# Will this change to a Trainium2 kernel pass its check?

The kernel runs 3 model parts in a row (qwen306, citri, f5) on the 8 cores of one Trainium2 chip. It is written with Tile and Bass and kept as a source tree under src/, which a build step joins into one file. The check builds it, runs it in the instruction-level simulator with the race detector on, and compares the outputs with a reference. The source before the change passes.

## The change

~~~diff
--- a/src/citri/taps.py
+++ b/src/citri/taps.py
@@ -17,7 +17,7 @@
     ctx.kept[f"citri{b}"] = dict(cols=cols, w_sq=w_sq, w_ex=w_ex, b_sq_in=b_sq)
 def vectors(ctx, b):
     nc, const, w = ctx.nc, ctx.arena.const, ctx.kept[f"citri{b}"]
-    w["cols"].turn(7)
+    w["cols"].turn(3)
     for n in NAMES:
         w[n] = w["cols"][f"citri_{n}{b}"]
     w["half_ls"] = const(f"half_ls{b}", [P, KD], F32)
@@ -27,14 +27,14 @@
         nc.vector.tensor_copy(w[n + "_bf"], w[n])
     w["squeezed"] = const(f"squeezed{b}", [SQ + 1, 1], BF16)
     nc.vector.memset(w["squeezed"], 1.0)
-def matrices(ctx, b):
-    g, w, n = ctx.nc.gpsimd, ctx.kept[f"citri{b}"], 6
-    w["diag"] = ctx.sb(f"taps_diag{b}", [P, TAPS * KD, P], BF16, plan.DIAG + 7680 * b)
+PIECES = 5
+def matrix(ctx, b, i):
+    w, n = ctx.kept[f"citri{b}"], TAPS * KD // PIECES
+    if i == 0:
+        w["diag"] = ctx.sb(f"taps_diag{b}", [P, TAPS * KD, P], BF16, plan.DIAG + 7680 * b)
     ident = ctx.kept["ident"].unsqueeze(1).to_broadcast([P, n, P])
-    def build(i):
-        taps = w["taps"][:, i : i + n].unsqueeze(2).to_broadcast([P, n, P])
-        return lambda: g.tensor_tensor(w["diag"][:, i : i + n, :], ident, taps, ALU.mult)
-    return [build(i) for i in range(0, TAPS * KD, n)]
+    taps = w["taps"][:, n * i : n * i + n].unsqueeze(2).to_broadcast([P, n, P])
+    ctx.nc.gpsimd.tensor_tensor(w["diag"][:, n * i : n * i + n, :], ident, taps, ALU.mult)
 def biases(ctx, b):
     nc, const, w = ctx.nc, ctx.arena.const, ctx.kept[f"citri{b}"]
     up = [ctx.stream.take(f"cup{b}_{j}") for j in range(3)]
--- a/src/f5/mod.py
+++ b/src/f5/mod.py
@@ -9,7 +9,7 @@
     ctx.kept["f5_cols"] = Columns(ctx, "f5", [f"f5_{n}" for n in NAMES], plan.ROWS)
 def vectors(ctx):
     cols = ctx.kept["f5_cols"]
-    cols.turn(7)
+    cols.turn(3)
     ctx.kept["f5"] = {n: cols[f"f5_{n}"] for n in NAMES}
 def loads(ctx):
     return row_blocks("mod", ctx.ins["f5_w_mod"], 4)
--- a/src/qwen/attention.py
+++ b/src/qwen/attention.py
@@ -63,6 +63,6 @@
             exchange.scatter(self.ctx, self.recv[h], send)
     def steps(self, fill):
         stages = [(2, self.normalize), (0, self.scores), (0, self.shift), (1, self.exponents), (2, self.turn)]
-        stages += [(2, self.evacuate), (3, self.mix), (3, self.store)]
+        stages += [(3, self.evacuate), (5, self.store), (4, self.mix)]
         return pipeline.Pipeline(HEADS * TT, stages, fill)
 
--- a/src/qwen/config.py
+++ b/src/qwen/config.py
@@ -6,5 +6,4 @@
 FRONT, CITRI, HALO = 48, 80, 4
 SPLIT = 384
 OWN = FRONT + CITRI + 2 * HALO
-XCOLS = T + HALO
 
--- a/src/qwen/load.py
+++ b/src/qwen/load.py
@@ -1,4 +1,4 @@
-from src.common.base import ALU, BF16, P
+from src.common.base import ALU, BF16, F32, P
 from src.common.vectors import Columns
 from src.qwen import plan
 from src.qwen.config import HD, KD, TT
@@ -11,11 +11,13 @@
     kept["x"] = []
     for i in range(2):
         tile_of_x(ctx, i, nc.scalar)
-    w = ctx.sb("wqkv", [P, KD, 512], BF16, plan.WQKV)
-    for name, lo, hi in (("q", 0, 256), ("k", 256, 384), ("v", 384, 512)):
-        src = ins[f"qwen306_w_{name}"][:, :].rearrange("(k p) n -> p k n", p=P)
-        nc.sync.dma_start(out=w[:, :, lo:hi], in_=src)
-    kept["vec"] = Columns(ctx, "qwen", ["qwen306_g_a", "qwen306_g_m"], plan.PROB, nc.gpsimd)
+    w = ctx.sb("wqkv", [P, KD * 512], BF16, plan.WQKV)
+    for name, lo, cols in (("q", 0, 256), ("k", 256, 128), ("v", 384, 128)):
+        src = ins[f"qwen306_w_{name}"][:, :].rearrange("(p k) n -> p (k n)", p=P)
+        nc.sync.dma_start(out=w[:, KD * lo : KD * (lo + cols)], in_=src)
+    g_a = ctx.sb("g_a_in", [P, KD], BF16, plan.PROB)
+    nc.gpsimd.dma_start(out=g_a, in_=ins["qwen306_g_a"][:].rearrange("(p k) -> p k", p=P))
+    kept["vec"] = Columns(ctx, "qwen", ["qwen306_g_m"], plan.PROB + 32, nc.gpsimd)
     raw = ctx.sb("trig_raw", [P, 2, TT, HD // 2], BF16, plan.RAW)
     gains = ctx.sb("trig_gain", [P, 2, HD], BF16, plan.RAW + 2048)
     for i, name in enumerate(("qn", "kn")):
@@ -26,11 +28,15 @@
         tile_of_x(ctx, i, nc.sync)
     cos = ctx.sb("cos", [P, TT, 3, HD], BF16, plan.TABLES)
     sin = ctx.sb("sin", [P, TT, 3, HD], BF16, plan.TABLES + 6144)
-    kept.update(wqkv=w, trig_raw=raw, trig_gain=gains, cos=cos, sin=sin)
+    kept.update(wqkv=w, g_a_in=g_a, trig_raw=raw, trig_gain=gains, cos=cos, sin=sin)
 def gain_rows(ctx):
-    w, g = ctx.kept["wqkv"], ctx.kept["vec"]["qwen306_g_a"]
-    for k in range(KD):
-        ctx.nc.vector.tensor_scalar(w[:, k, :], w[:, k, :], g[:, k : k + 1], None, ALU.mult)
+    nc, w, const = ctx.nc, ctx.kept["wqkv"], ctx.arena.const
+    g = const("g_a", [P, KD], F32)
+    nc.vector.tensor_copy(g, ctx.kept["g_a_in"])
+    parts = [w[:, KD * lo : KD * hi].rearrange("p (k n) -> p k n", k=KD) for lo, hi in ((0, 256), (256, 384), (384, 512))]
+    for part in parts:
+        nc.vector.tensor_tensor(part, part, g.unsqueeze(2).to_broadcast(list(part.shape)), ALU.mult)
+    ctx.kept["w_qkv"] = parts
 def tables(ctx, tiles):
     raw, gains, cos, sin = (ctx.kept[n] for n in ("trig_raw", "trig_gain", "cos", "sin"))
     half, n_tiles = HD // 2, tiles.stop - tiles.start
--- a/src/qwen/plan.py
+++ b/src/qwen/plan.py
@@ -4,6 +4,7 @@
 TABLES = WQKV + 8192
 RAW = TABLES + 2 * 6144
 XT = WORK
+OWN_ROWS = XT
 QKT = XT + 16512
 VALS = QKT + 6144
 MIXS = VALS + 2048
--- a/src/qwen/qkv.py
+++ b/src/qwen/qkv.py
@@ -1,13 +1,12 @@
 from src.common import norms, pipeline, turn
 from src.common.base import ACT, ALU, AX, BF16, F32, P, ds
 from src.qwen import plan
-from src.qwen.config import CITRI, EPS, FRONT, HALO, HD, KD, OWN, SCALE, SPLIT, T, TT, XCOLS
+from src.qwen.config import CITRI, EPS, FRONT, HALO, HD, KD, OWN, SCALE, SPLIT, T, TT
 LO, HI = slice(0, HD // 2), slice(HD // 2, HD)
 class Qkv:
     def __init__(self, ctx):
-        self.ctx, nc = ctx, ctx.nc
-        self.xT = ctx.sb("xT", [P, KD, XCOLS + 4], BF16, plan.XT)
-        nc.gpsimd.memset(self.xT[:, :, T:], 0.0)
+        self.ctx = ctx
+        self.xT = ctx.sb("xT", [P, KD, T], BF16, plan.XT)
         self.qkT = ctx.sb("qkT", [P, 3, T], BF16, plan.QKT)
         self.vals = ctx.sb("vals", [P, TT, HD], BF16, plan.VALS)
         self.small = ctx.sb("qk_small", [P, TT, 12], F32, plan.SMALL)
@@ -15,7 +14,7 @@
     def turn_x(self, i):
         t = self.banks["x", i] = self.ctx.bank(f"xturn{i}", [P, KD, P], BF16, i % 2)
         x = self.ctx.kept["x"][i]
-        turn.blocks(self.ctx, t, [x[:, P * k : P * k + P] for k in range(KD)])
+        turn.blocks(self.ctx, t, [x[:, k::KD] for k in range(KD)])
     def evacuate_x(self, i):
         turn.split(self.ctx, self.xT[:, :, P * i : P * i + P], self.banks.pop(("x", i)), 4)
     def square_x(self, i):
@@ -28,9 +27,9 @@
         norms.rsqrt_by_pow(self.ctx, s[:, 3:4], s[:, 1:2])
     def matmuls(self, i):
         ps = self.banks["qkv", i] = self.ctx.bank(f"qkv{i}", [P, 4 * HD], F32, 2 + i % 2)
-        w = self.ctx.kept["wqkv"]
-        for k in range(KD):
-            self.ctx.nc.tensor.matmul(ps, self.xT[:, k, P * i : P * i + P], w[:, k, :], start=k == 0, stop=k == KD - 1)
+        for cols, w in zip((slice(0, 256), slice(256, 384), slice(384, 512)), self.ctx.kept["w_qkv"]):
+            for k in range(KD):
+                self.ctx.nc.tensor.matmul(ps[:, cols], self.xT[:, k, P * i : P * i + P], w[:, k, :], start=k == 0, stop=k == KD - 1)
     def copy_out(self, i):
         nc, ps = self.ctx.nc, self.banks.pop(("qkv", i))
         at = plan.TEMP + (i % plan.TEMP_BUFS) * plan.TEMP_BUF
@@ -70,14 +69,25 @@
         stages = [(4, self.scale), (0, self.turn_x), (1, self.matmuls), (4, self.turn_qk), (2, self.copy_out)]
         stages += [(0, self.evacuate_x), (0, self.square_x), (1, self.x_factor), (2, self.sums)]
         stages += [(2, self.qk_factors), (2, self.rope), (5, self.evacuate_qk)]
-        self.ctx.kept.update(qkT=self.qkT, vals=self.vals, xT=self.xT)
+        self.ctx.kept.update(qkT=self.qkT, vals=self.vals)
         pipeline.run(TT, stages, fill)
+def load_own(ctx):
+    nc, x, me, rows = ctx.nc, ctx.ins["qwen306_x"], ctx.kept["pid_sync"], []
+    for i, (first, n) in enumerate(((me * FRONT, FRONT), (me * CITRI + SPLIT - HALO, CITRI + HALO), (me % 7 * CITRI + SPLIT + CITRI, HALO))):
+        at = plan.OWN_ROWS + 2048 * min(i, 1)
+        if i < 2:
+            tile = ctx.sb(f"x_own{i}", [FRONT, KD * P] if i == 0 else [CITRI + 2 * HALO, KD * P], BF16, at)
+            rows.append(tile)
+        part = tile[:n] if i < 2 else tile[CITRI + HALO :]
+        nc.sync.dma_start(out=part, in_=x[ds(first, n), :])
+    ctx.kept["x_own"] = rows
 def keep_own(ctx):
-    g, xT, me = ctx.nc.gpsimd, ctx.kept["xT"], ctx.kept["pid"]
-    own = ctx.sb("xres", [P, KD, OWN], BF16, plan.XRES)
-    g.tensor_copy(own[:, :, :FRONT], xT[:, :, ds(me * FRONT, FRONT)])
-    g.tensor_copy(own[:, :, FRONT:], xT[:, :, ds(me * CITRI + (SPLIT - HALO), CITRI + 2 * HALO)])
-    left = own[:, :, FRONT : FRONT + HALO]
-    g.tensor_scalar(left, left, ctx.kept["not_first"], None, ALU.mult)
+    nc, own = ctx.nc, ctx.sb("xres", [P, KD, OWN], BF16, plan.XRES)
+    for b, (cols, rows) in enumerate(zip((slice(0, FRONT), slice(FRONT, OWN)), ctx.kept["x_own"])):
+        t = ctx.bank(f"own_turned{b}", [P, KD, rows.shape[0]], BF16, 4 + b)
+        turn.blocks(ctx, t, [rows[:, P * k : P * k + P] for k in range(KD)])
+        nc.scalar.copy(own[:, :, cols], t)
+    for cols, flag in ((slice(FRONT, FRONT + HALO), "not_first"), (slice(OWN - HALO, OWN), "not_last")):
+        nc.vector.tensor_scalar(own[:, :, cols], own[:, :, cols], ctx.kept[flag], None, ALU.mult)
     ctx.kept["xres"] = own
 
--- a/src/schedule.py
+++ b/src/schedule.py
@@ -24,35 +24,38 @@
     arena.close()
 def start(ctx):
     kept = ctx.kept
+    kept["pid_sync"] = ctx.nc.sync.partition_id()
     kept["to_first"] = exchange.ToFirst(ctx)
     consts.first(ctx)
     load.start(ctx)
     consts.build(ctx)
     act.use(ctx, act.EXP)
-    ctx.stream.add(oproj.loads(ctx) + mod.loads(ctx) + mlp.loads(ctx))
+    hidden = mlp.loads(ctx)
+    ctx.stream.add(oproj.loads(ctx) + hidden[:2] + mod.loads(ctx) + hidden[2:])
     ctx.stream.add(citri_ffn.loads(ctx, 0) + citri_ffn.loads(ctx, 1) + prepare.loads(ctx))
     ctx.stream.add(f5_oproj.loads(ctx) + f5_ffn.loads(ctx))
     for b in range(2):
         taps.load(ctx, b)
     mod.load(ctx)
     ctx.stream.start(8)
+    load.gain_rows(ctx)
     kept["vec"].turn(7)
-    load.gain_rows(ctx)
     load.tables(ctx, slice(0, 4))
     consts.flags(ctx)
 def qwen(ctx):
     heads, att = qkv.Qkv(ctx), attention.Attention(ctx)
-    vectors = [lambda: taps.vectors(ctx, 0), lambda: taps.vectors(ctx, 1), lambda: mod.vectors(ctx), lambda: mod.condition(ctx)]
-    steps = att.steps(spread(vectors, 9, 2))
+    steps = att.steps({})
     heads.run(merge({0: [lambda: load.tables(ctx, slice(4, 8))]}, spread([steps.step] * 4, 9)))
-    qkv.keep_own(ctx)
+    qkv.load_own(ctx)
     ctx.stream.start(RING_SLOTS)
     steps.run()
+    qkv.keep_own(ctx)
     prepare.load(ctx)
     oproj.run(ctx, att.recv)
-    build = taps.matrices(ctx, 0) + taps.matrices(ctx, 1)
-    late = {1: [lambda: mod.run(ctx)], 20: [lambda: prepare.widen(ctx)], 22: [lambda: mod.columns(ctx)]}
-    mlp.Mlp(ctx).run(merge(spread(build, 3), late), {1: [lambda: prepare.tables(ctx)]})
+    vectors = [lambda: taps.vectors(ctx, 0), lambda: taps.vectors(ctx, 1), lambda: mod.vectors(ctx), lambda: mod.condition(ctx)]
+    build = [lambda i=i, b=b: taps.matrix(ctx, b, i) for b in range(2) for i in range(taps.PIECES)]
+    late = {5: [lambda: mod.run(ctx)], 20: [lambda: prepare.widen(ctx)], 22: [lambda: mod.columns(ctx)]}
+    mlp.Mlp(ctx).run(merge(spread(vectors, 1), late, spread(build, 7)), {1: [lambda: prepare.tables(ctx)]})
 def citri(ctx):
     def first_wait():
         for work in taps.biases(ctx, 1):
~~~

## Review

The diff moves taps.vectors, mod.vectors and mod.condition from the attention's fill into the MLP's, where the taps matrices already were, and changes turn(7) to turn(3) in taps and mod. The first look follows the fill call in the diff: which PSUM banks does the MLP itself hold while the moved vectors run?

~~~text
$ cat -n src/qwen/mlp.py | sed -n '1,80p'
1	from src.common import pipeline
2	from src.common.base import ACT, ALU, BF16, F32, P
3	from src.common.stream import column_blocks, row_blocks
4	from src.qwen import oproj, plan
5	from src.qwen.config import FT, KD, OWN
6	GROUPS = ((6, 7, 0), (1, 2, 3), (4, 5))
7	def loads(ctx):
8	    gate, up = (column_blocks(f"q{n}", ctx.ins[f"qwen306_w_{n}"], 512) for n in ("gate", "up"))
9	    return [x for pair in zip(gate, up) for x in pair] + row_blocks("qdown", ctx.ins["qwen306_w_down"], 4)
10	class Mlp:
11	    def __init__(self, ctx):
12	        self.ctx, self.banks, self.both, self.act = ctx, {}, {}, {}
13	        self.hid = ctx.sb("hid", [P, FT, OWN], BF16, plan.HID)
14	    def matmuls(self, m):
15	        nc, xg, stream, j = self.ctx.nc, self.ctx.kept["xg"], self.ctx.stream, m // 4
16	        ps = self.banks[m] = self.ctx.bank(f"gate_up{m}", [P, 2, OWN], F32, 4 + m % 4)
17	        cols = slice(P * (m % 4), P * (m % 4) + P)
18	        for i, w in enumerate((stream.take(f"qgate{j}"), stream.take(f"qup{j}"))):
19	            for k in range(KD):
20	                nc.tensor.matmul(ps[:, i, :], w[:, k, cols], xg[:, k, :], start=k == 0, stop=k == KD - 1)
21	        if m == 0:
22	            oproj.factor(self.ctx)
23	        if m % 4 == 3:
24	            stream.done(f"qgate{j}")
25	            stream.done(f"qup{j}")
26	    def scale(self, m):
27	        rstd, at = self.ctx.kept["rstd_m"], plan.GATE + plan.GATE_BUF * (m % 4)
28	        both = self.both[m] = self.ctx.sb(f"gate_up_n{m}", [P, 2, OWN], F32, at)
29	        self.ctx.nc.vector.tensor_tensor(both, self.banks.pop(m), rstd.unsqueeze(1).to_broadcast([P, 2, OWN]), ALU.mult)
30	    def activate(self, m):
31	        act = self.act[m] = self.ctx.sb(f"act{m}", [P, OWN], F32, plan.GATE + plan.GATE_BUF * (m % 4) + 1088)
32	        self.ctx.nc.scalar.activation(act, self.both[m][:, 0, :], ACT.Silu)
33	    def multiply(self, m):
34	        self.ctx.nc.vector.tensor_tensor(self.hid[:, m, :], self.act.pop(m), self.both.pop(m)[:, 1, :], ALU.mult)
35	    def down(self, b):
36	        nc, down = self.ctx.nc, [self.ctx.stream.take(f"qdown{j}") for j in range(FT // 4)]
37	        ps = self.banks[b] = self.ctx.bank(f"down{b}", [P, len(GROUPS[b]), OWN], F32, b)
38	        for i, n in enumerate(GROUPS[b]):
39	            for m in range(FT):
40	                lhs = down[m // 4][:, m % 4, P * n : P * n + P]
41	                nc.tensor.matmul(ps[:, i, :], lhs, self.hid[:, m, :], start=m == 0, stop=m == FT - 1)
42	    def add(self, b):
43	        tiles, ps, kept = GROUPS[b], self.banks.pop(b), self.ctx.kept
44	        cuts = [i for i in range(len(tiles)) if i == 0 or tiles[i] != tiles[i - 1] + 1] + [len(tiles)]
45	        for i, j in zip(cuts, cuts[1:]):
46	            sl = slice(tiles[i], tiles[i] + j - i)
47	            self.ctx.nc.vector.tensor_tensor(kept["y0T"][:, sl], ps[:, i:j], kept["x1"][:, sl], ALU.add)
48	    def run(self, fill, fill_down):
49	        stages = [(0, self.matmuls), (1, self.scale), (1, self.activate), (2, self.multiply)]
50	        pipeline.run(FT, stages, fill)
51	        self.ctx.kept["y0T"] = self.ctx.sb("y0T", [P, KD, OWN], BF16, plan.Y0)
52	        pipeline.run(len(GROUPS), [(0, self.down), (1, self.add)], fill_down)
53	        for j in range(FT // 4):
54	            self.ctx.stream.done(f"qdown{j}")
~~~

Line 16 puts gate_up tiles on banks 4 to 7 and line 37 puts down tiles on banks 0 to 2; placement of fill lies in pipeline, not in these lines. The diff sends the moved vectors through Columns.turn, so what bank does turn(3) take, and where do the columns lie before the turn?

~~~text
$ cat -n src/common/vectors.py | sed -n '1,50p'
1	from src.common.base import BF16, F32, P
2	class Columns:
3	    def __init__(self, ctx, name, names, rows_at, queue=None):
4	        n, self.ctx, self.name, self.where, self.cols = 0, ctx, name, {}, None
5	        parts = []
6	        for v in names:
7	            ap = ctx.ins[v]
8	            flat = ap[:] if len(ap.shape) == 1 else ap[:, :].flatten()
9	            count = flat.shape[0] // P
10	            parts.append((flat.rearrange("(k p) -> k p", p=P), n, count))
11	            self.where[v] = slice(n, n + count)
12	            n += count
13	        assert n <= P
14	        self.rows = ctx.sb(name + "_rows", [n, P], BF16, rows_at)
15	        for src, first, count in parts:
16	            (queue or ctx.nc.sync).dma_start(out=self.rows[first : first + count, :], in_=src)
17	    def turn(self, bank):
18	        n = self.rows.shape[0]
19	        turned = self.ctx.bank(self.name + "_turned", [P, n], BF16, bank)
20	        self.ctx.nc.tensor.transpose(turned, self.rows, self.ctx.kept["ident"][:n, :n])
21	        self.cols = self.ctx.arena.const(self.name + "_cols", [P, n], F32)
22	        self.ctx.nc.vector.tensor_copy(self.cols, turned)
23	    def __getitem__(self, v):
24	        return self.cols[:, self.where[v]]
~~~

Line 19 allocates the turned tile on the given bank, so the moved turns land on bank 3 instead of 7; line 14 places the rows in SBUF and the transpose of line 20 reads them there. The diff places OWN_ROWS at XT, g_a_in at PROB and delays the ROWS readers: what other regions of plan overlap those addresses?

~~~text
$ cat -n src/qwen/plan.py | sed -n '1,60p'
1	from src.common.arena import LATE, WORK
2	XIN = LATE
3	WQKV = XIN + 8 * 2048
4	TABLES = WQKV + 8192
5	RAW = TABLES + 2 * 6144
6	XT = WORK
7	QKT = XT + 16512
8	VALS = QKT + 6144
9	MIXS = VALS + 2048
10	MIXR = MIXS + 4352
11	XRES = MIXR + 4352
12	TEMP = XRES + 2176
13	TEMP_BUF, TEMP_BUFS = 4 * 768, 3
14	SMALL = TEMP + TEMP_BUFS * TEMP_BUF
15	PROB = SMALL + 1536
16	PROB_BUFS = 3
17	PT = PROB + PROB_BUFS * 2048
18	PT_BUFS = 3
19	END = PT + PT_BUFS * 2048
20	X1 = QKT
21	XG = X1 + 4352
22	SQ = TEMP
23	HID = SQ + 2176
24	RSTD = HID + 6528
25	GATE = RSTD + 544 + 32
26	GATE_BUF = 3 * 544
27	Y0 = GATE + 4 * GATE_BUF
28	Y0F = GATE
29	Y0C = GATE + 2048
~~~

The diff leans on offsets named plan.ROWS and plan.DIAG in taps and f5, and on PROB and XT here. Which files place tiles through plan offsets, and which of those tiles could meet the rows, the diagonals or the own rows?

~~~text
$ grep -rnE 'plan\.(ROWS|DIAG|PROB|XT|WORK|HID|GATE|Y0|X|R|O|S)|^(ROWS|DIAG|WORK|STREAM|ROWS) *=' src
src/citri/squeeze.py:7:    pool = ctx.sb(f"pool{b}", [P, KD], F32, plan.SMALL)
src/citri/squeeze.py:8:    pool_bf = ctx.sb(f"pool_bf{b}", [P, KD], BF16, plan.SMALL + 32)
src/citri/squeeze.py:29:    t = ctx.sb(f"gate_{b}", [P, KD], F32, plan.SMALL + 64)
src/citri/plan.py:18:DIAG = WORK
src/citri/conv.py:25:    high, low = (ctx.sb(f"minus_mean{i}", [1, width], BF16, plan.RSTD + 192 * i) for i in range(2))
src/citri/conv.py:44:    m = ctx.sb(f"ln_mean_{name}", [P, width], F32, plan.RSTD)
src/citri/conv.py:52:    sq = ctx.sb(f"ln_sq_{name}", [P, KD, width], BF16, plan.SQ)
src/citri/conv.py:56:    rstd = ctx.sb(f"ln_rstd_{name}", [P, width], F32, plan.RSTD + 352)
src/citri/taps.py:32:    w["diag"] = ctx.sb(f"taps_diag{b}", [P, TAPS * KD, P], BF16, plan.DIAG + 7680 * b)
src/citri/ffn.py:11:        self.hid = ctx.sb(f"c_hid{b}", [P, FT, width], BF16, plan.HID)
src/citri/blocks.py:12:    both = ctx.sb(f"c_both{b}", [P, KD, width], F32, plan.XB)
src/citri/blocks.py:36:    cx = convolved(ctx, "both", both, plan.XBB, plan.CX, (2, 3))
src/citri/blocks.py:46:    x1 = ctx.sb("c_x1", [P, KD, OWN], F32, plan.X1)
src/qwen/output.py:7:    for b, (name, col, n, at, row) in enumerate((("front", 0, FRONT, plan.Y0F, 0), ("citri", FRONT + HALO, CITRI, plan.Y0C, SPLIT))):
src/qwen/mlp.py:13:        self.hid = ctx.sb("hid", [P, FT, OWN], BF16, plan.HID)
src/qwen/mlp.py:27:        rstd, at = self.ctx.kept["rstd_m"], plan.GATE + plan.GATE_BUF * (m % 4)
src/qwen/mlp.py:31:        act = self.act[m] = self.ctx.sb(f"act{m}", [P, OWN], F32, plan.GATE + plan.GATE_BUF * (m % 4) + 1088)
src/qwen/mlp.py:51:        self.ctx.kept["y0T"] = self.ctx.sb("y0T", [P, KD, OWN], BF16, plan.Y0)
src/qwen/attention.py:10:        self.small = ctx.sb("att_small", [P, HEADS * TT, 4], F32, plan.SMALL + 512)
src/qwen/attention.py:29:        self.prob[n] = self.ctx.sb(f"p{n}", list(s.shape), BF16, plan.PROB + (n % plan.PROB_BUFS) * 2048)
src/qwen/load.py:6:    tile = ctx.sb(f"x_{i}", [P, KD * P], BF16, plan.XIN + 2048 * i)
src/qwen/load.py:18:    kept["vec"] = Columns(ctx, "qwen", ["qwen306_g_a", "qwen306_g_m"], plan.PROB, nc.gpsimd)
src/qwen/load.py:19:    raw = ctx.sb("trig_raw", [P, 2, TT, HD // 2], BF16, plan.RAW)
src/qwen/load.py:20:    gains = ctx.sb("trig_gain", [P, 2, HD], BF16, plan.RAW + 2048)
src/qwen/qkv.py:9:        self.xT = ctx.sb("xT", [P, KD, XCOLS + 4], BF16, plan.XT)
src/qwen/qkv.py:13:        self.small = ctx.sb("qk_small", [P, TT, 12], F32, plan.SMALL)
src/qwen/qkv.py:77:    own = ctx.sb("xres", [P, KD, OWN], BF16, plan.XRES)
src/qwen/oproj.py:12:    x1 = ctx.sb("x1", [P, KD, OWN], F32, plan.X1)
src/qwen/oproj.py:13:    xg = ctx.sb("xg", [P, KD, OWN], BF16, plan.XG)
src/qwen/oproj.py:14:    sq = ctx.sb("x1_sq", [P, KD, OWN], BF16, plan.SQ)
src/qwen/oproj.py:39:    rstd = ctx.sb("rstd_m", [P, OWN], F32, plan.RSTD)
src/common/arena.py:9:WORK = CONST + CONST_BYTES
src/f5/plan.py:6:ROWS = WORK + 67 * 1024 + 5888 + 2048 + 256
src/f5/mod.py:9:    ctx.kept["f5_cols"] = Columns(ctx, "f5", [f"f5_{n}" for n in NAMES], plan.ROWS)
src/f5/enter.py:36:    xr = ctx.kept["f5_xr"] = ctx.sb("f5_xr", [P, KD, 64], BF16, plan.XR)
src/f5/attention.py:46:        self.small = ctx.sb("f5_att_small", [P, 2 * TT, 4], F32, plan.SMALL)
src/f5/attention.py:57:        self.prob[n] = self.ctx.sb(f"f5_p{n}", [P, T], BF16, plan.PROB + 1024 * (n % 3))
src/f5/ffn.py:12:        self.hid = ctx.sb("f5_hid", [P, FT, OWN], BF16, plan.HID)
src/f5/oproj.py:14:    start = ctx.sb(f"{name}_start", [P, KD, OWN], F32, plan.XB)
src/f5/oproj.py:34:    x1 = gated(ctx, "f5_x1", ps, mod[2], start, F32, plan.X1)
(44 lines in all)
~~~

The hazards are rows held longer (f5 rows at WORK plus 67*1024+5888+2048+256, f5/plan.py line 6) meeting other tiles, bank 3 shared, own rows and diagonals in XT, and stream order waiting on moved takes. The grep printed arena.py line 9, so where do CONST, WORK, LATE and the ring lie?

~~~text
$ cat -n src/common/arena.py | sed -n '1,70p'
1	from contextlib import ExitStack
2	from concourse import mybir
3	BANK = 2048
4	RING_SLOT, RING_SLOTS = 8192, 13
5	RING = 0
6	LATE = RING + 8 * RING_SLOT
7	CONST = RING + RING_SLOT * RING_SLOTS
8	CONST_BYTES = 10240
9	WORK = CONST + CONST_BYTES
10	LIMIT = 192 * 1024
11	def nbytes(shape, dtype):
12	    size = mybir.dt.size(dtype)
13	    for n in shape[1:]:
14	        size *= n
15	    return size
16	class Arena:
17	    def __init__(self, tc):
18	        self.tc, self.stack = tc, ExitStack()
19	        self.sbuf = self.stack.enter_context(tc.sbuf_pool(name="arena", bufs=1))
20	        self.psum = self.stack.enter_context(tc.psum_pool(name="banks", bufs=1))
21	        self.const_at = CONST
22	        self.count = 0
23	    def close(self):
24	        self.stack.close()
25	    def tag(self):
26	        self.count += 1
27	        return f"t{self.count}"
28	    def sb(self, name, shape, dtype, at):
29	        assert at % 32 == 0 and at + nbytes(shape, dtype) <= LIMIT, (name, at)
30	        return self.sbuf.tile(list(shape), dtype, name=name, tag=self.tag(), offset=at)
31	    def const(self, name, shape, dtype):
32	        at = self.const_at
33	        self.const_at += -(-nbytes(shape, dtype) // 32) * 32
34	        assert self.const_at <= CONST + CONST_BYTES, name
35	        return self.sb(name, shape, dtype, at)
36	    def bank(self, name, shape, dtype, bank):
37	        return self.psum.tile(list(shape), dtype, name=name, tag=self.tag(), offset=bank * BANK)
~~~

Lines 5 to 10 give the ring at 0, LATE at 8 slots, WORK at 13*8192+10240=116736 and LIMIT at 196608; overlap waiting is delegated to the pool and is not shown. The diff builds taps matrices from w taps after vectors: where do the taps rows lie, and which tiles and stream takes do taps functions need?

~~~text
$ cat -n src/citri/taps.py | sed -n '1,60p'
1	from src.citri import plan
2	from src.citri.config import FT, KD, SQ, TAPS
3	from src.common.base import ALU, BF16, F32, P
4	from src.common.vectors import Columns
5	NAMES = ("taps", "g_a", "b_a", "b_up", "b_down", "ls")
6	def load(ctx, b):
7	    nc, ins, const = ctx.nc, ctx.ins, ctx.arena.const
8	    at = plan.MISC + 2688 * b
9	    w_sq = ctx.sb(f"w_sq{b}", [P, KD, SQ], BF16, at)
10	    nc.sync.dma_start(out=w_sq, in_=ins[f"citri_w_sq{b}"][:, :].rearrange("(k p) n -> p k n", p=P))
11	    w_ex = ctx.sb(f"w_ex{b}", [SQ + 1, KD * P], BF16, at + 1152)
12	    nc.sync.dma_start(out=w_ex[:SQ, :], in_=ins[f"citri_w_ex{b}"][:, :])
13	    nc.sync.dma_start(out=w_ex[SQ:, :], in_=ins[f"citri_b_ex{b}"][:].unsqueeze(0))
14	    b_sq = const(f"b_sq_in{b}", [SQ, 1], BF16)
15	    nc.sync.dma_start(out=b_sq, in_=ins[f"citri_b_sq{b}"][:].unsqueeze(1))
16	    cols = Columns(ctx, f"citri{b}", [f"citri_{n}{b}" for n in NAMES], plan.MISC + 5376 + 256 * b)
17	    ctx.kept[f"citri{b}"] = dict(cols=cols, w_sq=w_sq, w_ex=w_ex, b_sq_in=b_sq)
18	def vectors(ctx, b):
19	    nc, const, w = ctx.nc, ctx.arena.const, ctx.kept[f"citri{b}"]
20	    w["cols"].turn(7)
21	    for n in NAMES:
22	        w[n] = w["cols"][f"citri_{n}{b}"]
23	    w["half_ls"] = const(f"half_ls{b}", [P, KD], F32)
24	    nc.vector.tensor_scalar(w["half_ls"], w["ls"], 0.5, None, ALU.mult)
25	    for n in ("b_a", "b_down", "g_a", "taps"):
26	        w[n + "_bf"] = const(f"{n}_bf{b}", list(w[n].shape), BF16)
27	        nc.vector.tensor_copy(w[n + "_bf"], w[n])
28	    w["squeezed"] = const(f"squeezed{b}", [SQ + 1, 1], BF16)
29	    nc.vector.memset(w["squeezed"], 1.0)
30	def matrices(ctx, b):
31	    g, w, n = ctx.nc.gpsimd, ctx.kept[f"citri{b}"], 6
32	    w["diag"] = ctx.sb(f"taps_diag{b}", [P, TAPS * KD, P], BF16, plan.DIAG + 7680 * b)
33	    ident = ctx.kept["ident"].unsqueeze(1).to_broadcast([P, n, P])
34	    def build(i):
35	        taps = w["taps"][:, i : i + n].unsqueeze(2).to_broadcast([P, n, P])
36	        return lambda: g.tensor_tensor(w["diag"][:, i : i + n, :], ident, taps, ALU.mult)
37	    return [build(i) for i in range(0, TAPS * KD, n)]
38	def biases(ctx, b):
39	    nc, const, w = ctx.nc, ctx.arena.const, ctx.kept[f"citri{b}"]
40	    up = [ctx.stream.take(f"cup{b}_{j}") for j in range(3)]
41	    ps = ctx.bank(f"c_bias{b}", [P, FT + 1], F32, 7)
42	    def columns(tiles):
43	        for m in tiles:
44	            for k in range(KD):
45	                lhs = up[k // 2][:, k % 2, P * m : P * m + P]
46	                nc.tensor.matmul(ps[:, m : m + 1], lhs, w["b_a_bf"][:, k : k + 1], start=k == 0, stop=k == KD - 1)
47	    def sums():
48	        for k in range(KD):
49	            nc.tensor.matmul(ps[:SQ, FT:], w["w_sq"][:, k, :], w["b_down_bf"][:, k : k + 1], start=k == 0, stop=k == KD - 1)
50	        w["up_bias"] = const(f"up_bias{b}", [P, FT], F32)
51	        nc.vector.tensor_tensor(w["up_bias"], ps[:, :FT], w["b_up"], ALU.add)
52	        w["sq_bias"] = const(f"sq_bias{b}", [SQ, 1], F32)
53	        nc.vector.tensor_tensor(w["sq_bias"], ps[:SQ, FT:], w["b_sq_in"], ALU.add)
54	    return [lambda t=t: columns(range(t, t + 3)) for t in range(0, FT, 3)] + [sums]
~~~

Lines 8 to 16 place taps rows from MISC+5376+256*b, and line 32 the diagonals from DIAG; the value of MISC is not shown. The diff moves mod.vectors and mod.condition into the MLP's fill, and mod.run from key 1 of that fill to key 5: which banks, stream takes, activations and rows do they need?

~~~text
$ cat -n src/f5/mod.py | sed -n '1,60p'
1	from src.common import exchange
2	from src.common.base import ACT, ALU, BF16, F32, P
3	from src.common.stream import row_blocks
4	from src.common.vectors import Columns
5	from src.f5 import plan
6	from src.f5.config import KD
7	NAMES = ("cond", "b_mod", "b_q", "b_k", "b_v", "b_o", "b_up", "b_down")
8	def load(ctx):
9	    ctx.kept["f5_cols"] = Columns(ctx, "f5", [f"f5_{n}" for n in NAMES], plan.ROWS)
10	def vectors(ctx):
11	    cols = ctx.kept["f5_cols"]
12	    cols.turn(7)
13	    ctx.kept["f5"] = {n: cols[f"f5_{n}"] for n in NAMES}
14	def loads(ctx):
15	    return row_blocks("mod", ctx.ins["f5_w_mod"], 4)
16	def condition(ctx):
17	    nc, cond, const = ctx.nc, ctx.kept["f5"]["cond"], ctx.arena.const
18	    t = const("silu_t", [P, KD], F32)
19	    nc.scalar.activation(t, cond, ACT.Tanh, scale=0.5)
20	    nc.vector.tensor_scalar(t, t, 0.5, 0.5, ALU.mult, ALU.add)
21	    silu = const("silu", [P, KD], BF16)
22	    nc.vector.tensor_tensor(silu, t, cond, ALU.mult)
23	    ctx.kept["silu"] = silu
24	def run(ctx):
25	    nc, vec, const, silu = ctx.nc, ctx.kept["f5"], ctx.arena.const, ctx.kept["silu"]
26	    ps = ctx.bank("mod_own", [P, 6], F32, 7)
27	    w = [ctx.stream.take(f"mod{j}") for j in range(2)]
28	    for m in range(6):
29	        for k in range(KD):
30	            lhs = w[k // 4][:, k % 4, P * m : P * m + P]
31	            nc.tensor.matmul(ps[:, m : m + 1], lhs, silu[:, k : k + 1], start=k == 0, stop=k == KD - 1)
32	    for j in range(2):
33	        ctx.stream.done(f"mod{j}")
34	    mine = const("mod_mine", [P, 6], F32)
35	    nc.vector.tensor_tensor(mine, ps, vec["b_mod"], ALU.add)
36	    every = ctx.kept["mod_every"] = const("mod_every", [P, 8, 6], F32)
37	    exchange.gather(ctx, every, mine)
38	def columns(ctx):
39	    flat = ctx.kept["mod_every"].rearrange("p r m -> p (r m)")
40	    mod = ctx.kept["mod"] = [flat[:, 8 * j : 8 * j + 8] for j in range(6)]
41	    for j in (1, 4):
42	        ctx.nc.vector.tensor_scalar(mod[j], mod[j], 1.0, None, ALU.add)
~~~

The diff also reorders the stream around hidden[:2] and mod.loads in start and sets the fill keys of the MLP: what else in schedule.py runs beside the moved work?

~~~text
$ cat -n src/schedule.py | sed -n '1,80p'
1	from src.citri import blocks, taps
2	from src.citri import ffn as citri_ffn
3	from src.citri import output as y1_output
4	from src.common import act, consts, exchange, warm
5	from src.common.arena import RING_SLOTS, Arena
6	from src.common.base import P, BF16, Ctx
7	from src.common.pipeline import merge, spread
8	from src.common.stream import Stream
9	from src.f5 import attention as f5_attention
10	from src.f5 import enter, mod, prepare
11	from src.f5 import ffn as f5_ffn
12	from src.f5 import oproj as f5_oproj
13	from src.f5 import plan as fplan
14	from src.qwen import attention, load, mlp, oproj, output, qkv
15	def run(tc, ins, outs):
16	    arena = Arena(tc)
17	    ctx = Ctx(tc, ins, outs, arena)
18	    ctx.stream = Stream(ctx)
19	    with tc.manual_schedule():
20	        start(ctx)
21	        qwen(ctx)
22	        citri(ctx)
23	        f5(ctx)
24	    arena.close()
25	def start(ctx):
26	    kept = ctx.kept
27	    kept["to_first"] = exchange.ToFirst(ctx)
28	    consts.first(ctx)
29	    load.start(ctx)
30	    consts.build(ctx)
31	    act.use(ctx, act.EXP)
32	    ctx.stream.add(oproj.loads(ctx) + mod.loads(ctx) + mlp.loads(ctx))
33	    ctx.stream.add(citri_ffn.loads(ctx, 0) + citri_ffn.loads(ctx, 1) + prepare.loads(ctx))
34	    ctx.stream.add(f5_oproj.loads(ctx) + f5_ffn.loads(ctx))
35	    for b in range(2):
36	        taps.load(ctx, b)
37	    mod.load(ctx)
38	    ctx.stream.start(8)
39	    kept["vec"].turn(7)
40	    load.gain_rows(ctx)
41	    load.tables(ctx, slice(0, 4))
42	    consts.flags(ctx)
43	def qwen(ctx):
44	    heads, att = qkv.Qkv(ctx), attention.Attention(ctx)
45	    vectors = [lambda: taps.vectors(ctx, 0), lambda: taps.vectors(ctx, 1), lambda: mod.vectors(ctx), lambda: mod.condition(ctx)]
46	    steps = att.steps(spread(vectors, 9, 2))
47	    heads.run(merge({0: [lambda: load.tables(ctx, slice(4, 8))]}, spread([steps.step] * 4, 9)))
48	    qkv.keep_own(ctx)
49	    ctx.stream.start(RING_SLOTS)
50	    steps.run()
51	    prepare.load(ctx)
52	    oproj.run(ctx, att.recv)
53	    build = taps.matrices(ctx, 0) + taps.matrices(ctx, 1)
54	    late = {1: [lambda: mod.run(ctx)], 20: [lambda: prepare.widen(ctx)], 22: [lambda: mod.columns(ctx)]}
55	    mlp.Mlp(ctx).run(merge(spread(build, 3), late), {1: [lambda: prepare.tables(ctx)]})
56	def citri(ctx):
57	    def first_wait():
58	        for work in taps.biases(ctx, 1):
59	            work()
60	    def second_wait():
61	        output.run(ctx)
62	        prepare.weights(ctx)
63	        prepare.up_bias(ctx)
64	    blocks.first(ctx, ctx.kept["y0T"][:, :6, 48:], first_wait)
65	    blocks.second(ctx, second_wait)
66	def f5(ctx):
67	    kept = ctx.kept
68	    enter.run(ctx)
69	    y1_output.run(ctx)
70	    warm.matmuls(ctx, 12, 7)
71	    heads = f5_attention.Attention(ctx)
72	    enter.residual(ctx)
73	    send = heads.run()
74	    base = f5_oproj.gate_base(ctx, "f5_x1", kept["mod"][2], kept["f5_xr"], kept["f5"]["b_o"])
75	    recv = ctx.sb("f5_mix_recv", [P, 8, 64], BF16, fplan.MIXR)
76	    exchange.scatter(ctx, recv, send.rearrange("p (s t) -> p s t", s=8))
77	    warm.matmuls(ctx, 8, 7)
78	    kept["to_first"].store()
79	    f5_ffn.output(ctx, f5_ffn.Ffn(ctx, *f5_oproj.run(ctx, recv, base)).run())
~~~

mod.run takes bank 7 at step 5, where gate_up3 was scaled at step 4 and gate_up7 comes at step 7; the modified order also puts prepare.load before the rows are turned, and mod.condition uses Tanh (mod.py line 19) inside the MLP. The keys of spread are not shown. Where are MISC and WORK based tiles placed, where are tables chosen, and where are flags set?

~~~text
$ grep -rnE 'WORK|MISC|act\.use|ACT\.Tanh|not_last|transpose\(|def use|^(EXP|SILU)|^[A-Z0-9]+ = (ROWS|LIMIT|WORK)|prepare\.|_table|sb\("f5_[a-w]' src
src/citri/squeeze.py:30:    nc.scalar.activation(t, ex, ACT.Tanh, scale=0.5)
src/citri/plan.py:1:from src.common.arena import WORK
src/citri/plan.py:2:C = WORK + 25 * 1024 - 896
src/citri/plan.py:18:DIAG = WORK
src/citri/plan.py:19:MISC = WORK + 67 * 1024
src/citri/conv.py:51:    act.use(ctx, act.LN_EXP)
src/citri/taps.py:8:    at = plan.MISC + 2688 * b
src/citri/taps.py:16:    cols = Columns(ctx, f"citri{b}", [f"citri_{n}{b}" for n in NAMES], plan.MISC + 5376 + 256 * b)
src/citri/ffn.py:23:            act.use(self.ctx, act.GELU)
src/citri/blocks.py:22:    for end, flag in ((slice(0, 2), "not_first"), (slice(width - 2, width), "not_last")):
src/qwen/plan.py:1:from src.common.arena import LATE, WORK
src/qwen/plan.py:6:XT = WORK
src/qwen/oproj.py:28:    act.use(ctx, act.LN_EXP)
src/qwen/oproj.py:41:    act.use(ctx, act.SILU)
src/schedule.py:31:    act.use(ctx, act.EXP)
src/schedule.py:33:    ctx.stream.add(citri_ffn.loads(ctx, 0) + citri_ffn.loads(ctx, 1) + prepare.loads(ctx))
src/schedule.py:51:    prepare.load(ctx)
src/schedule.py:54:    late = {1: [lambda: mod.run(ctx)], 20: [lambda: prepare.widen(ctx)], 22: [lambda: mod.columns(ctx)]}
src/schedule.py:55:    mlp.Mlp(ctx).run(merge(spread(build, 3), late), {1: [lambda: prepare.tables(ctx)]})
src/schedule.py:62:        prepare.weights(ctx)
src/schedule.py:63:        prepare.up_bias(ctx)
src/schedule.py:75:    recv = ctx.sb("f5_mix_recv", [P, 8, 64], BF16, fplan.MIXR)
src/common/turn.py:5:        ctx.nc.tensor.transpose(out[:, i], x, ident[:n, :n])
src/common/act.py:1:EXP = "exp_and_others"
src/common/act.py:3:SILU = "silu_and_others"
src/common/act.py:5:def use(ctx, name):
src/common/act.py:6:    ctx.nc.scalar.preload_act_table_set(name)
src/common/arena.py:9:WORK = CONST + CONST_BYTES
src/common/consts.py:25:    for i, name in enumerate(("not_first", "not_last")):
src/common/vectors.py:20:        self.ctx.nc.tensor.transpose(turned, self.rows, self.ctx.kept["ident"][:n, :n])
src/f5/plan.py:1:from src.common.arena import WORK
src/f5/plan.py:2:COS = WORK + 67 * 1024 + 5888
src/f5/plan.py:3:WEFF = WORK + 58880
src/f5/plan.py:4:TRIG = WORK + 54784
src/f5/plan.py:5:PERM = WORK + 67 * 1024 + 5888 + 2048
src/f5/plan.py:6:ROWS = WORK + 67 * 1024 + 5888 + 2048 + 256
src/f5/plan.py:7:N1 = WORK + 28 * 1024
src/f5/plan.py:8:NG = WORK
src/f5/plan.py:9:LANDING = WORK
src/f5/plan.py:11:Y1C = WORK + 60 * 1024
(54 lines in all)
~~~

MISC rows end at WORK+67*1024+5376+512, which is COS, and f5 ROWS start 256 above PERM, so the rows meet none of those plan offsets. act.py line 3 gives silu_and_others; whether it holds Tanh is open. The diff puts evacuate, store and mix at stages 3, 5 and 4: which bank, PT buffer and output does each hold?

~~~text
$ cat -n src/qwen/attention.py | sed -n '1,70p'
1	from src.common import exchange, pipeline, softmax, turn
2	from src.common.base import BF16, F32, P
3	from src.qwen import plan
4	from src.qwen.config import CITRI, FRONT, HALO, HEADS, OWN, SPLIT, TT
5	FIRST, END = FRONT + HALO, FRONT + HALO + CITRI
6	GROUPS = [(0, SPLIT)] + [(SPLIT + 2 * CITRI * g, SPLIT + 2 * CITRI * (g + 1)) for g in range(4)]
7	class Attention:
8	    def __init__(self, ctx):
9	        self.ctx, self.kept = ctx, ctx.kept
10	        self.small = ctx.sb("att_small", [P, HEADS * TT, 4], F32, plan.SMALL + 512)
11	        self.s, self.prob, self.turned, self.pt, self.banks, self.recv = {}, {}, {}, {}, {}, []
12	        self.send = [ctx.sb(f"mix_send{h}", [P, 8, OWN], BF16, plan.MIXS + 2176 * h) for h in range(HEADS)]
13	        for send in self.send:
14	            ctx.nc.gpsimd.memset(send[:, 0, FRONT:FIRST], 0.0)
15	            ctx.nc.gpsimd.memset(send[:, 7, END:], 0.0)
16	    def scores(self, n):
17	        nc, qkT = self.ctx.nc, self.kept["qkT"]
18	        h, i = divmod(n, TT)
19	        wide = P * (i + 1)
20	        s = self.s[n] = self.ctx.bank(f"s{n}", [P, wide], F32, 2 * (n % 2))
21	        for lo in range(0, wide, 512):
22	            hi = min(wide, lo + 512)
23	            nc.tensor.matmul(s[:, lo:hi], qkT[:, h, P * i : P * i + P], qkT[:, 2, lo:hi], start=True, stop=hi < wide)
24	        nc.tensor.matmul(s[:, wide - P :], self.kept["ident"], self.kept["causal"], start=False, stop=True)
25	    def shift(self, n):
26	        softmax.shift(self.ctx, self.s[n], self.small[:, n])
27	    def exponents(self, n):
28	        s = self.s.pop(n)
29	        self.prob[n] = self.ctx.sb(f"p{n}", list(s.shape), BF16, plan.PROB + (n % plan.PROB_BUFS) * 2048)
30	        softmax.exponents(self.ctx, self.prob[n], s, self.small[:, n])
31	    def normalize(self, n):
32	        softmax.normalize(self.ctx, self.prob[n], self.small[:, n])
33	    def turn(self, n):
34	        prob, blocks = self.prob.pop(n), n % TT + 1
35	        self.turned[n] = self.ctx.bank(f"pturn{n}", [P, blocks, P], BF16, 4 + n % 2)
36	        turn.blocks(self.ctx, self.turned[n], [prob[:, P * j : P * j + P] for j in range(blocks)])
37	    def evacuate(self, n):
38	        blocks = n % TT + 1
39	        self.pt[n] = self.ctx.sb(f"pt{n}", [P, blocks, P], BF16, plan.PT + (n % plan.PT_BUFS) * 2048)
40	        turn.evacuate(self.ctx, True, self.pt[n], self.turned.pop(n))
41	    def mix(self, n):
42	        (h, i), pt = divmod(n, TT), self.pt.pop(n)
43	        for g, (lo, hi) in enumerate(GROUPS):
44	            first, last = max(lo, P * i), min(hi, P * i + P)
45	            if first >= last:
46	                continue
47	            if lo >= P * i:
48	                self.banks[g] = self.ctx.bank(f"mix{h}_{g}", [P, hi - lo], F32, 6 + g % 2)
49	            for j in range(i + 1):
50	                out, rhs = self.banks[g][:, first - lo : last - lo], pt[:, j, first - P * i : last - P * i]
51	                self.ctx.nc.tensor.matmul(out, self.kept["vals"][:, j, :], rhs, start=j == 0, stop=j == i)
52	    def store(self, n):
53	        (h, i), copy = divmod(n, TT), self.ctx.nc.vector.tensor_copy
54	        send = self.send[h]
55	        for g, (lo, hi) in enumerate(GROUPS):
56	            if P * i < hi <= P * i + P:
57	                part = send[:, :, :FRONT] if g == 0 else send[:, 2 * g - 2 : 2 * g, FIRST:END]
58	                copy(part, self.banks.pop(g).rearrange("p (s a) -> p s a", a=part.shape[2]))
59	        if i == TT - 1:
60	            copy(send[:, 1:, FRONT:FIRST], send[:, :7, END - HALO : END])
61	            copy(send[:, :7, END:], send[:, 1:, FIRST : FIRST + HALO])
62	            self.recv.append(self.ctx.sb(f"mix_recv{h}", [P, 8, OWN], BF16, plan.MIXR + 2176 * h))
63	            exchange.scatter(self.ctx, self.recv[h], send)
64	    def steps(self, fill):
65	        stages = [(2, self.normalize), (0, self.scores), (0, self.shift), (1, self.exponents), (2, self.turn)]
66	        stages += [(2, self.evacuate), (3, self.mix), (3, self.store)]
67	        return pipeline.Pipeline(HEADS * TT, stages, fill)
~~~

GROUPS on banks 6 and 7 keep the sequence mix n, store n, mix n+1; pturn and pt are read one step after allocation. The last stage listed is now mix at 4 while store is at 5: how does pipeline.py compute its length, and how do spread and merge place keys?

~~~text
$ cat -n src/common/pipeline.py | sed -n '1,60p'
1	class Pipeline:
2	    def __init__(self, count, stages, fill=None):
3	        self.count, self.stages, self.fill, self.next = count, stages, fill or {}, 0
4	        self.steps = count + max(lag for lag, _ in stages)
5	    def step(self):
6	        if self.next < self.steps:
7	            for lag, stage in self.stages:
8	                if 0 <= self.next - lag < self.count:
9	                    stage(self.next - lag)
10	            for other in self.fill.get(self.next, ()):
11	                other()
12	            self.next += 1
13	    def run(self):
14	        while self.next < self.steps:
15	            self.step()
16	def run(count, stages, fill=None):
17	    Pipeline(count, stages, fill).run()
18	def spread(work, first, step=1, each=1):
19	    return {first + step * (i // each): work[i : i + each] for i in range(0, len(work), each)}
20	def merge(*fills):
21	    out = {}
22	    for fill in fills:
23	        for step, work in fill.items():
24	            out.setdefault(step, []).extend(work)
25	    return out
~~~

Line 4 takes the largest lag and line 19 gives vectors steps 1 to 4 and the ten pieces steps 7 to 16, inside the 24+2 steps (HID to RSTD is 6528 bytes, 272 per block), so nothing is cut. Two library questions remain: does the silu table set hold Tanh or switch by itself, and can an expression with a remainder stand in a sync address?

~~~text
$ grep -rnE 'silu_and_others|def __mod__|def __rmod__|def partition_id|def preload_act_table_set|exp_and_others|[Aa]ct_?[Tt]able_?[Ll]oad|[Tt]anh.*(table|set)' lib/concourse
(library or docs, not printed)
~~~

The last grep answered both questions in part: expressions_rust.pyi lines 119 and 120 define the remainder, and act_sets.py lines 19 to 21 say that, for a Bass kernel, table loads are inserted by Bacc.insert_act_table_loads wherever an instruction needs a function missing from the set that is guaranteed to be loaded there; whether the silu set holds Tanh was not shown. How a placed tile waits for an older one was not read, and the exchange code, the stream ring and oproj banks stay unread. Does the changed kernel pass the check?

## Verdict

1. Weights, g_a and x columns all take the (p k) split: x[:, k::KD] meets rows p*KD+k of each weight, so the sums keep their value. The own rows keep contiguous blocks for xres.
2. Own rows at XT take 4096 bytes of the 16512 below QKT. Rows me*80+380 plus 84, and me%7*80+464 plus 4, stay within 1024, and flags zero the outer halos. Tile likely makes the sync DMA wait for the xT readers.
3. Attention: pipeline.py line 4 uses the largest lag. Store n stands before mix n+1, so banks 6 and 7 keep their sequence. pturn n is evacuated at n+3 and its bank returns at n+4; pt n is read at n+4 and its buffer returns at n+6.
4. Vectors run at MLP steps 1 to 4 on bank 3; the gate_up tiles lie on banks 4 to 7, the down tiles on 0 to 2. Citri rows end at WORK+74496, where COS starts; f5 rows start at WORK+76800. The late turns lose no rows to these.
5. mod.run at step 5 takes bank 7 after scale(3) at step 4 and before gate_up7 at step 7. Stream order, gate0, up0, mod, gate1, matches the order of done calls; the ring code is unread.
6. Tanh now runs among Silu calls: act_sets.py line 19 says loads are placed by the build. This and the unread exchange weigh most; both likely hold.

Forecast: passes.

## The check

~~~text
tile_stack_qwen306_citri_f5.py: 38 modules, 1393 lines
Relative error of output 0 in the simulator: 2.975e-03
Relative error of output 1 in the simulator: 3.545e-03
Relative error of output 2 in the simulator: 4.466e-03
1 passed
~~~

## What the pass rests on

The check printed a pass with errors 2.975e-03, 3.545e-03 and 4.466e-03. In the new stages store n precedes mix n+1 in a step, and mix0_1 and mix0_3 share bank 7 (attention.py line 48). What does the library say of a tile placed at an offset that an older, still used tile holds?

~~~text
$ grep -rnE 'offset.*(overlap|release|tile)|overlap|deadlocked waiting|last use|auto.?release|implicit.*release' lib/concourse/tile.py
(library or docs, not printed)
~~~

arena.py line 37 places banks by offset with a tag of their own: what do the pages in docs say happens when a reader of the older tile comes after the newer tile in the program?

~~~text
$ grep -rnE 'overlap.*(tile|pool|offset)|offset=|waiting for tile slot|released|deadlock' docs
(library or docs, not printed)
~~~

tile.py lines 78, 596 and 2147 name overlaps without answering; the page programming-models/02-tile.md at line 48 says that a first write to a placed tile waits for earlier tiles there. What do its following lines say happens when the older tile is read after the newer tile is written?

~~~text
$ cat -n docs/trainium-docs/programming-models/02-tile.md | sed -n '46,68p'
(library or docs, not printed)
~~~

Line 48 of that page says that a tile placed with an offset gets its first write only after every earlier-written tile on those bytes has been used for the last time. Line 62 names a deadlock at the compile where a single instruction has its input tile and its output tile on shared bytes; a wait that cannot end likely stops the build too. A store one step later would then stand behind shift of the next scores; attention.py line 26 calls softmax.shift, so which engines do shift and normalize use, and on what do they wait?

~~~text
$ cat -n src/common/softmax.py | sed -n '1,40p'
1	from src.common.base import ACT, ALU, AX
2	def shift(ctx, scores, small):
3	    ctx.nc.vector.tensor_reduce(small[:, 0:1], scores, AX.X, ALU.max, negate=True)
4	def exponents(ctx, prob, scores, small):
5	    ctx.nc.scalar.activation(prob, scores, ACT.Exp, bias=small[:, 0:1], accum_out=small[:, 2:3])
6	def normalize(ctx, prob, small):
7	    nc = ctx.nc
8	    nc.vector.reciprocal(small[:, 3:4], small[:, 2:3])
9	    nc.vector.tensor_scalar(prob, prob, small[:, 3:4], None, ALU.mult)
~~~

softmax.py line 3 puts shift on the vector engine, where it waits for the scores; line 9 puts normalize there too. mix 5 at step 9 writes mix0_3 on bank 7, which mix0_1 holds until store 4 (attention.py lines 48 and 56). Does the kernel stop when store 4 moves to step 10, behind shift 10?

The lag of 5 on store, listed before mix at lag 4, guards banks 6 and 7: store 4 copies mix0_1 out of bank 7 at step 9, before mix 5 writes mix0_3 there. With lag 6, store 4 comes at step 10 behind shift 10 on the vector engine. Shift 10 waits for scores 10, which stand behind mix 5 on the tensor engine, and mix 5 waits for store 4. This cycle should make Tile refuse the kernel.

~~~diff
--- a/src/qwen/attention.py
+++ b/src/qwen/attention.py
@@ -63,6 +63,6 @@
             exchange.scatter(self.ctx, self.recv[h], send)
     def steps(self, fill):
         stages = [(2, self.normalize), (0, self.scores), (0, self.shift), (1, self.exponents), (2, self.turn)]
-        stages += [(3, self.evacuate), (5, self.store), (4, self.mix)]
+        stages += [(3, self.evacuate), (6, self.store), (4, self.mix)]
         return pipeline.Pipeline(HEADS * TT, stages, fill)
 
~~~

A deadlock at the build is likely: Tile's scheduler should stop on a wait for the bank 7 tile mix0_3, whose matmul needs the last use of mix0_1, before any core runs.

~~~text
tile_stack_qwen306_citri_f5.py: 38 modules, 1393 lines
E   concourse.bass_interp.DeadlockException: Deadlock detected!
E   Tile mix0_3_936 (needed by I-937, InstMatmult from src/qwen/attention.py:51) is waiting for a slot of tag 't160' of pool 'banks' (bufs=1); live tiles on the bytes of that tag's free slots: mix0_1_876.
E   If tiles on the same bytes must be live at the same time, give one of them other bytes, for example with offset= or a larger ring window.
Core 0 deadlocked waiting for tile slot mix0_3_936 (space=PSUM, bytes=262144, tag=Some("t160_banks_98")) in I-937
(cores stuck: [0]; every core's waits and its program are in check.log)
1 failed
~~~

## Why

In src/qwen/attention.py, mix0_1 and mix0_3 both lie on bank 7. In the changed kernel store(4), which copies mix0_1 out, comes in step 9 ahead of mix(5), which first writes mix0_3; the check passed. With store at lag 6 and nothing else altered, Tile's scheduler stopped the build: mix0_3 waited for a slot while mix0_1 was live. By the code, store(4) then stood behind shift(10), which needs scores(10), issued after mix(5); the message does not print that chain. The runs do not isolate the turns on bank 3, mod.run at step 5, the own rows at XT or the stream order. To carry away: where store(4) was issued before mix(5), in the source before the change and in the changed kernel, the check passed; where it came a step after, the build deadlocked.

Read before the verdict: src/qwen/mlp.py:1-80, src/common/vectors.py:1-50, src/qwen/plan.py:1-60, src/common/arena.py:1-70, src/citri/taps.py:1-60, src/f5/mod.py:1-60, src/schedule.py:1-80, src/qwen/attention.py:1-70, src/common/pipeline.py:1-60.
